# Will this change to a Trainium2 kernel pass its check?

The kernel runs 3 model parts in a row (nomic, lumina, bloom560) on the 8 cores of one Trainium2 chip. It is written with Tile and Bass and kept as a source tree under src/, which a build step joins into one file. The check builds it, runs it in the instruction-level simulator with the race detector on, and compares the outputs with a reference. The source before the change passes.

## The change

~~~diff
--- a/src/common/stream.py
+++ b/src/common/stream.py
@@ -18,6 +18,8 @@
     def hold(self, *marks):
         for m in marks:
             m.wait(self.eng)
+    def quiet(self, *posts):
+        self.hold(*posts, *(p.left for p in posts))
     def need(self, eng, *names):
         for name in names:
             for m in self.landed[name]:
--- a/src/lumina/flow.py
+++ b/src/lumina/flow.py
@@ -40,7 +40,7 @@
     l_qkv.value(core, vring, next(tiles))
     for f in maxima:
         f()
-        core.warm(core.banks.slot[1], 1)
+        core.warm(core.banks.slot[1], 2)
     turned.wait(pe)
     far.wait(v)
     att.spread_pair("l_pair")
@@ -53,14 +53,14 @@
     arrived, attended = l_att.send(core, exchange, att.scaled), core.now()
     x2 = l_out.project(core, arrived)
     projected = core.pe.mark()
-    core.stream.hold(*arrived)
+    core.stream.quiet(*arrived)
     b_cache.up(core, attended)
     marks = l_out.normalize(core, x2)
     came, next_came = l_out.share(core, exchange, marks)
     l_out.keep(core, arrived, x2)
     joined = l_out.join(core, came, next_came)
     b_att.prepare(core)
-    core.stream.hold(came)
+    core.stream.quiet(came, next_came)
     core.l_units.load(3, [projected])
     free = [*core.now(), y_came.left]
     b_att.loads(core)
@@ -72,7 +72,7 @@
     joined.wait(pe)
     l_ffn.hidden(core, core.l_units, range(EARLY))
     parts_came = l_ffn.early(core, exchange, core.dve.mark())
-    core.stream.hold(parts_came)
+    core.stream.quiet(parts_came)
     core.l_units.load(EARLY)
     steps = bloom.layer(core, exchange, parts_came, x2_came)
     between = lambda: next(steps, None)
--- a/src/lumina/fold.py
+++ b/src/lumina/fold.py
@@ -41,8 +41,9 @@
         rows, col, heads = (slice(64 * n, 64 * (n + 1)), 2, SINGLE) if single else (slice(0, 128), n, PAIR)
         accumulate(core, ps[rows, col:col + 1], [(raw[:, n, k, heads], mod0[:, k:k + 1]) for k in range(KD)])
     if single:
+        _kept(core, ps)
+    else:
         accumulate(core, ps[0:1, 64:256], [(mod0[:, k:k + 1], raw[:, 2, k, :]) for k in range(KD)])
-        _kept(core, ps)
 def _kept(core, ps):
     t, v = core.t, core.nc.vector
     core.pe.by(core.last_matmul).wait(v)
--- a/src/nomic/flow.py
+++ b/src/nomic/flow.py
@@ -23,8 +23,8 @@
     consts.load(core, region, (1e-05, 1e-06), lambda: (n_in.tables(core), n_in.early(core)))
     n_in.values(core)
     core.params = Params(core, region)
-def bulk(core, after):
-    core.stream.hold(*after)
+def bulk(core, came):
+    core.stream.quiet(came)
     n_in.late(core)
     l_in.projections(core)
 def small(core):
@@ -41,8 +41,8 @@
     came = prep.share_x(core, exchange, [core.dve.mark(), core.act.mark()])
     n_qkv.gather_single(core)
     ready = prep.tables(core)
-    bulk(core, [came, came.left])
-    rope = Rope(core, core.t["n_rope_at"], UNIT, "halves", core.banks.ring(0, 1), core.banks.ring(2))
+    bulk(core, came)
+    rope = Rope(core, core.t["n_rope_at"], UNIT, "halves", core.banks.ring(0), core.banks.ring(2))
     kinds = {"k": n_qkv.keys_a, "q": n_qkv.queries_a, "s": n_qkv.single_b}
     jobs = [kinds[kind](core, int(chunk)) for kind, chunk in ("s0", "s1", "k0", "s2", "s3", "k1", "q0", "q1", "k2", "k3")]
     for m in came.own:
@@ -57,7 +57,7 @@
     att = n_att.bound(core)
     att.lend(4, 6)
     maxima = iter(att.plan((0, 1), [lambda: l_prep.spread(core)]))
-    vring, tiles = core.banks.ring(3), iter(range(10))
+    vring, tiles = core.banks.ring(3, 1), iter(range(10))
     for i, job in enumerate(jobs[2:]):
         if i == 1:
             came.wait(pe)
@@ -85,7 +85,7 @@
     att.run()
     core.banks.unwide(att.wide)
     arrived = n_att.send(core, exchange, att.scaled)
-    core.stream.hold(arrived[-1], arrived[-1].left)
+    core.stream.quiet(arrived[-1])
     n_in.down(core, free)
     tiles = n_out.begin(core, arrived)
     core.params.turn(core.banks.slot[4])
~~~

## Review

The change touches fold.py's single branch, ring choices, warm counts and stream holds. This read of src/lumina/fold.py asks what _kept reads and for which branch the third accumulation and the _kept call were meant.

~~~text
$ cat -n src/lumina/fold.py | sed -n '1,75p'
1	from src.common.heads import PAIR, SINGLE
2	from src.common.mm import accumulate
3	from src.common.sems import Ring, Slot
4	from src.lumina import mod
5	from src.lumina.config import KD, KX
6	PARTS = ((slice(0, 2), PAIR, 0), (slice(0, 2), SINGLE, 256), (slice(2, 3), slice(0, 192), 384))
7	class Fold:
8	    FIRST = 3
9	    def __init__(self, core, came):
10	        self.core, self.came = core, came
11	        self.ring = Ring(Slot(core.t["l_fold"][:, i, :, :]) for i in range(2))
12	    def between(self, m):
13	        core = self.core
14	        if m == self.FIRST:
15	            core.mod_ready = mod.vectors(core, self.came)
16	            for eng in (core.nc.scalar, core.nc.vector):
17	                core.stream.need(eng, "l_wraw")
18	        if 0 < m - self.FIRST <= KX:
19	            self._weights(m - self.FIRST - 1)
20	    def _weights(self, k):
21	        core, t, v = self.core, self.core.t, self.core.nc.vector
22	        raw, plus = t["l_wraw"], t["l_plus"]
23	        tmp = self.ring.next()
24	        tmp.take(core.nc.scalar)
25	        mark = core.on_act(tmp.view, raw[:, :, KX + k, :], "Copy", (core.mod_ready,), scale=plus[:, 0, KX + k:KX + k + 1])
26	        mark.wait(v)
27	        for n, heads, at in PARTS:
28	            low, high = raw[:, n, k, heads], tmp.view[:, n, heads]
29	            out = t["l_wf"][:, k, at:at + (heads.stop - heads.start) * (n.stop - n.start)].rearrange("p (n c) -> p n c", n=n.stop - n.start)
30	            mark = core.dve.by(v.scalar_tensor_tensor(out, low, plus[:, 0, k:k + 1], high, core.alu.mult, core.alu.add))
31	        tmp.give(mark)
32	def biases(core, single):
33	    t, pe = core.t, core.nc.tensor
34	    raw, mod0 = t["l_wraw"], t["l_modb"]
35	    if not single:
36	        core.stream.need(pe, "l_wraw")
37	        core.mod_ready.wait(pe)
38	        core.banks.slot[6].take(pe)
39	    ps = core.banks.slot[6].view
40	    for n in range(2):
41	        rows, col, heads = (slice(64 * n, 64 * (n + 1)), 2, SINGLE) if single else (slice(0, 128), n, PAIR)
42	        accumulate(core, ps[rows, col:col + 1], [(raw[:, n, k, heads], mod0[:, k:k + 1]) for k in range(KD)])
43	    if single:
44	        accumulate(core, ps[0:1, 64:256], [(mod0[:, k:k + 1], raw[:, 2, k, :]) for k in range(KD)])
45	        _kept(core, ps)
46	def _kept(core, ps):
47	    t, v = core.t, core.nc.vector
48	    core.pe.by(core.last_matmul).wait(v)
49	    gains = [core.params.col(f"l_gain{m}") for m in range(3)]
50	    mark = core.dve.by(v.tensor_copy(t["l_bias"][:, 0, :], ps[:, 0:3]))
51	    core.dve.by(v.tensor_copy(t["l_vbias"][:, :], ps[0:1, 64:256]))
52	    mark.wait(v)
53	    for m in range(3):
54	        last = core.dve.by(v.tensor_mul(t["l_bias"][:, 1, m:m + 1], t["l_bias"][:, 0, m:m + 1], gains[m]))
55	    core.banks.slot[6].give(last)
56	    last.wait(core.nc.scalar)
57	def gate_rows(core, n):
58	    t, pe = core.t, core.nc.tensor
59	    j, out = ((2, t["l_m2"]), (5, t["l_m5"]))[n]
60	    for q in range(3):
61	        bank = core.banks.slot[(5, 7)[q % 2]]
62	        ps = bank.take(pe)
63	        for i in range(4):
64	            col = KD * j + 4 * q + i
65	            lhsT = t["l_modb"][:, col:col + 1].to_broadcast([128, 128])
66	            inst = core.nc.tensor.matmul(ps[:, 128 * i:128 * (i + 1)], lhsT=lhsT, rhs=core.c["ident"], start=True, stop=True)
67	        bank.give(core.on_act(out[:, 512 * q:512 * (q + 1)], ps, "Copy", (core.pe.by(inst),)))
~~~

The third accumulation in biases moves from the single=True call to the single=False call, while _kept stays with single=True. This read of src/nomic/flow.py asks which rings and slots rope and vring share, and what bulk and the stream holds come before.

~~~text
$ cat -n src/nomic/flow.py | sed -n '1,80p'
1	from src.bloom import cache as b_cache
2	from src.common import consts
3	from src.common.params import Params
4	from src.common.rope import Rope
5	from src.lumina import attention as l_att
6	from src.lumina import ffn as l_ffn
7	from src.lumina import fold as l_fold
8	from src.lumina import handover as l_hand
9	from src.lumina import inputs as l_in
10	from src.lumina import mod as l_mod
11	from src.lumina import prep as l_prep
12	from src.nomic import attention as n_att
13	from src.nomic import ffn as n_ffn
14	from src.nomic import finish as n_fin
15	from src.nomic import inputs as n_in
16	from src.nomic import out_proj as n_out
17	from src.nomic import prep, qkv as n_qkv
18	from src.nomic.config import MAIN, REST, UNIT
19	def begin(core, region):
20	    core.zeros_ready = core.dve.by(core.nc.vector.memset(core.t["zeros"][:, :], 0.0))
21	    core.padded = n_att.surround(core)
22	    core.pin_table()
23	    consts.load(core, region, (1e-05, 1e-06), lambda: (n_in.tables(core), n_in.early(core)))
24	    n_in.values(core)
25	    core.params = Params(core, region)
26	def bulk(core, after):
27	    core.stream.hold(*after)
28	    n_in.late(core)
29	    l_in.projections(core)
30	def small(core):
31	    for name in ("g_a", "b_a", "g_m", "b_m"):
32	        core.params.vector(f"n_{name}", core.ins[f"nomic_{name}"])
33	    l_in.vectors(core)
34	    l_in.tables(core)
35	    core.params.load(b_cache.vectors(core))
36	def layer(core, exchange):
37	    pe, v, act = core.nc.tensor, core.nc.vector, core.nc.scalar
38	    core.warm(core.banks.slot[4], 16)
39	    core.ident_ready.wait(pe)
40	    prep.turn_x(core, core.banks.ring(5, 6, 7, 3))
41	    came = prep.share_x(core, exchange, [core.dve.mark(), core.act.mark()])
42	    n_qkv.gather_single(core)
43	    ready = prep.tables(core)
44	    bulk(core, [came, came.left])
45	    rope = Rope(core, core.t["n_rope_at"], UNIT, "halves", core.banks.ring(0, 1), core.banks.ring(2))
46	    kinds = {"k": n_qkv.keys_a, "q": n_qkv.queries_a, "s": n_qkv.single_b}
47	    jobs = [kinds[kind](core, int(chunk)) for kind, chunk in ("s0", "s1", "k0", "s2", "s3", "k1", "q0", "q1", "k2", "k3")]
48	    for m in came.own:
49	        m.wait(pe)
50	    core.single.wait(pe)
51	    for job in jobs[:2]:
52	        rope.project(job)
53	    prep.turn_tables(core, core.banks.ring(2, 3), ready)
54	    core.cast()
55	    core.mark_all(pe, v)
56	    core.stream.need(pe, "w_k", "w_q")
57	    att = n_att.bound(core)
58	    att.lend(4, 6)
59	    maxima = iter(att.plan((0, 1), [lambda: l_prep.spread(core)]))
60	    vring, tiles = core.banks.ring(3), iter(range(10))
61	    for i, job in enumerate(jobs[2:]):
62	        if i == 1:
63	            came.wait(pe)
64	        rope.run(job, 1)
65	        if i == 3:
66	            single = core.dve.mark()
67	        if i > 3:
68	            single.wait(pe)
69	            core.padded.wait(pe)
70	            next(maxima)()
71	        n_qkv.value(core, vring, next(tiles))
72	    rope.flush().wait(pe)
73	    for kt in tiles:
74	        n_qkv.value(core, vring, kt)
75	        next(maxima)()
76	    came.left.wait(v)
77	    att.spread_pair("n_pair")
78	    att.take((0, 2), (4, 5, 6), 7)
79	    free = [*core.now(), came.left]
80	    n_in.up(core, free)
~~~

The stream.py lines of the diff show hold waiting every mark on self.eng, with quiet adding each post's left. This grep asks where left is set, and where biases and the posts are defined or called.

~~~text
$ grep -rnE '\.left|left=|Stream\(|biases\(|class |next_came|parts_came|def share|def early|def send|last_matmul' src
src/bloom/flow.py:7:def layer(core, exchange, parts_came, x2_came):
src/bloom/flow.py:12:    yield from b_qkv.gather_x(core, parts_came, x2_came)
src/bloom/flow.py:20:    core.stream.hold(came.left)
src/bloom/attention.py:88:        done = core.pe.by(core.last_matmul)
src/bloom/qkv.py:23:    done = core.pe.by(core.last_matmul)
src/bloom/out.py:36:    done = core.pe.by(core.last_matmul)
src/common/mm.py:5:    core.last_matmul = inst
src/common/params.py:4:class Params:
src/common/arena.py:5:class Arena:
src/common/arena.py:18:class Region:
src/common/core.py:7:class Core:
src/common/core.py:16:        self.stream, self.front = Stream(tc, nc.sync, "stream", 12, landed), Stream(tc, nc.scalar, "front", 12, landed)
src/common/banks.py:5:class Banks:
src/common/stream.py:2:class Stream:
src/common/rope.py:4:class Job:
src/common/rope.py:8:class Norm:
src/common/rope.py:11:class Rope:
src/common/attention.py:13:class Attention:
src/common/exchange.py:14:class Post:
src/common/exchange.py:16:        self.count, self.left, self.after, self.only = count, left, after, only
src/common/exchange.py:25:        self.mark.left = Mark(left, left.n)
src/common/exchange.py:51:            pool.remote_dma_fused(batch, local_sem=self.left.sem)
src/common/exchange.py:53:            pool.sem_inc(self.left.sem, max(self.own))
src/common/exchange.py:56:class Chore:
src/common/exchange.py:65:class Exchange:
src/common/exchange.py:68:    def post(self, name, moves, after=(), only=None, left=None):
src/common/exchange.py:79:        counts = {id(p.left): p.left for p in self.items if isinstance(p, Post)}
src/common/sems.py:1:class Mark:
src/common/sems.py:6:class Count:
src/common/sems.py:20:class Slot:
src/common/sems.py:30:class Ring:
src/common/glu.py:52:    core.pe.by(core.last_matmul).wait(v)
src/common/norms.py:2:class Moments:
src/nomic/flow.py:44:    bulk(core, [came, came.left])
src/nomic/flow.py:76:    came.left.wait(v)
src/nomic/flow.py:79:    free = [*core.now(), came.left]
src/nomic/flow.py:88:    core.stream.hold(arrived[-1], arrived[-1].left)
src/nomic/flow.py:113:    l_fold.biases(core, False)
src/nomic/flow.py:116:    l_fold.biases(core, True)
src/nomic/flow.py:119:    lefts = [main_came.left, rest_came.left, *(m.left for m in arrived)]
(69 lines in all)
~~~

The grep put biases(core, False) at nomic/flow.py line 113 and biases(core, True) at line 116, with left set in common/exchange.py. This read asks what runs between the two biases calls, and which banks are passed there.

~~~text
$ cat -n src/nomic/flow.py | sed -n '72,135p'
72	    rope.flush().wait(pe)
73	    for kt in tiles:
74	        n_qkv.value(core, vring, kt)
75	        next(maxima)()
76	    came.left.wait(v)
77	    att.spread_pair("n_pair")
78	    att.take((0, 2), (4, 5, 6), 7)
79	    free = [*core.now(), came.left]
80	    n_in.up(core, free)
81	    l_in.modulation(core)
82	    small(core)
83	    att.open()
84	    core.act.mark().wait(pe)
85	    att.run()
86	    core.banks.unwide(att.wide)
87	    arrived = n_att.send(core, exchange, att.scaled)
88	    core.stream.hold(arrived[-1], arrived[-1].left)
89	    n_in.down(core, free)
90	    tiles = n_out.begin(core, arrived)
91	    core.params.turn(core.banks.slot[4])
92	    core.params.ready.wait(act)
93	    scond = l_mod.condition(core)
94	    core.pin_table()
95	    l_prep.turn(core, core.banks.ring(5, 6), core.dve.mark())
96	    tiles = n_out.project(core, tiles, arrived)
97	    l_mod.matvec(core, range(5), scond)
98	    marks = n_out.normalize(core, tiles)
99	    came = n_out.send(core, exchange, marks)
100	    mod_came = l_mod.share(core, exchange, l_mod.matvec(core, range(5, 9), scond))
101	    x1 = n_out.natural(core)
102	    fold = l_fold.Fold(core, mod_came)
103	    hid = n_ffn.hidden(core, marks, came, fold.between)
104	    b_cache.load_keys(core, [core.pe.mark()])
105	    main_came, rest_came = n_ffn.sibling(core, exchange, hid)
106	    core.pin_table()
107	    x1.wait(pe)
108	    main, rest = n_ffn.own(core, main_came, rest_came)
109	    fed = core.pe.mark()
110	    y_main = n_fin.normalize(core, 0, MAIN, "main", *main)
111	    l_fold.gate_rows(core, 0)
112	    xn = l_hand.normalize(core, y_main)
113	    l_fold.biases(core, False)
114	    own = l_hand.turn(core, (core.banks.slot[4], core.banks.slot[0]), xn)
115	    near, far = l_hand.share(core, exchange, own)
116	    l_fold.biases(core, True)
117	    l_fold.gate_rows(core, 1)
118	    y_rest = n_fin.normalize(core, 1, REST, "rest", *rest)
119	    lefts = [main_came.left, rest_came.left, *(m.left for m in arrived)]
120	    core.l_padded = l_att.surround(core, exchange, [*core.now(), *lefts])
121	    y_came = n_fin.gather(core, exchange, [y_main, y_rest, far])
122	    core.l_units = l_ffn.Units(core)
123	    banks = core.banks.ring(0, 1, 2, 3)
124	    core.kt_ready = [b_cache.turn(core, banks, two) for two in range(8)][-2:]
125	    core.stream.hold(far)
126	    core.l_units.load(7, [fed, *lefts])
127	    l_in.out_projection(core, core.kt_ready)
128	    core.l_units.load(2, [*core.kt_ready, *lefts])
129	    return (*own, *near), far, y_came
~~~

The grep showed left set at src/common/exchange.py lines 16 and 25. This read asks who increments the left count, what Post and mark look like, and whether came carries a left attribute.

~~~text
$ cat -n src/common/exchange.py | sed -n '1,80p'
1	from concourse import bass
2	from src.common.sems import Mark
3	from src.common.topology import RANKS, address, die, engine_masks, rank_of
4	ROWS = 4
5	def _ones(masks):
6	    return sum(bin(m).count("1") for m in masks)
7	def _start(ap):
8	    return ap.start_partition() if str(ap.space).endswith("SB") or "SBUF" in str(ap.space) else 0
9	def _pieces(dst, src, engine, engines):
10	    at = (_start(dst) or _start(src)) // ROWS
11	    runs = sorted(range(engine, src.shape[0] // ROWS, engines), key=lambda j: ((at + j) >> 4, (at + j) & 7))
12	    first = len(runs) * engine // 16 % len(runs)
13	    return [([src[ROWS * j:ROWS * (j + 1)]], dst[ROWS * j:ROWS * (j + 1)]) for j in runs[first:] + runs[:first]]
14	class Post:
15	    def __init__(self, count, left, moves, after, only):
16	        self.count, self.left, self.after, self.only = count, left, after, only
17	        self.moves = [moves(r) for r in range(RANKS)]
18	        self._spread(16)
19	        if not self._even():
20	            self._spread(min(_ones([m]) for masks in self.masks for m in masks))
21	            assert self._even(), (self.came, self.own)
22	        count.n += max(self.came)
23	        left.n += max(self.own)
24	        self.mark = Mark(count, count.n)
25	        self.mark.left = Mark(left, left.n)
26	    def _spread(self, most):
27	        self.masks = [engine_masks(r, [(m[0], m[2].shape[0] // ROWS) for m in self.moves[r]], most, self.only) for r in range(RANKS)]
28	        self.own = [_ones(masks) for masks in self.masks]
29	        self.came = [0] * RANKS
30	        for moves, masks in zip(self.moves, self.masks):
31	            for (to, _, _), mask in zip(moves, masks):
32	                self.came[to] += _ones([mask])
33	    def _even(self):
34	        return len(set(self.came) - {0}) == 1 and len(set(self.own) - {0}) == 1
35	    def emit(self, pool, arm):
36	        r = rank_of(arm)
37	        for m in self.after:
38	            pool.wait_ge(m.count.sem, m.n)
39	        batch = []
40	        for (to, dst, src), mask in sorted(zip(self.moves[r], self.masks[r]), key=lambda m: die(m[0][0]) == die(r)):
41	            pa = address(arm, to)
42	            to_core = dict(rid=pa.rid, pnc=pa.pnc, write_sem=self.count.sem)
43	            if len(self.moves[r]) > 1:
44	                batch.append(bass.RemoteDMATransfer(dma_engine_mask=mask, srcs=[src], dsts=[bass.Dst(dst, **to_core)]))
45	                continue
46	            engines = [e for e in range(16) if mask >> e & 1]
47	            for i, e in enumerate(engines):
48	                pieces = [(s, [bass.Dst(d, **to_core)]) for s, d in _pieces(dst, src, i, len(engines))]
49	                batch.append(bass.RemoteDMATransfer(dma_engine_mask=1 << e, pieces=pieces))
50	        if batch:
51	            pool.remote_dma_fused(batch, local_sem=self.left.sem)
52	        else:
53	            pool.sem_inc(self.left.sem, max(self.own))
54	        if not self.came[r]:
55	            pool.sem_inc(self.count.sem, max(self.came))
56	class Chore:
57	    def __init__(self, count, build, after):
58	        self.count, self.build, self.after = count, build, after
59	        count.n += 1
60	        self.mark = Mark(count, count.n)
61	    def emit(self, pool, arm):
62	        for m in self.after:
63	            pool.wait_ge(m.count.sem, m.n)
64	        self.build(pool).then_inc(self.count.sem, 1)
65	class Exchange:
66	    def __init__(self, core):
67	        self.core, self.items = core, []
68	    def post(self, name, moves, after=(), only=None, left=None):
69	        p = Post(self.core.count(name), self.core.count((left or name) + "_left"), moves, list(after), only)
70	        self.items.append(p)
71	        p.mark.own = p.after
72	        return p.mark
73	    def chore(self, build, after=()):
74	        c = Chore(self.core.pool, build, list(after))
75	        self.items.append(c)
76	        return c.mark
77	    def emit(self):
78	        pool = self.core.nc.gpsimd
79	        counts = {id(p.left): p.left for p in self.items if isinstance(p, Post)}
80	        for arm in pool.switch_core_id(n=256):
~~~

The grep named src/common/banks.py line 5 for Banks. This read asks how a ring of banks is made from the slots and what wide and unwide do to them.

~~~text
$ cat -n src/common/banks.py | sed -n '1,50p'
1	from concourse import mybir
2	from src.common.sems import Ring, Slot
3	F32, BF16 = mybir.dt.float32, mybir.dt.bfloat16
4	BANK = 512
5	class Banks:
6	    def __init__(self, nc):
7	        self.all = nc.alloc_psum_tensor("psum_all", [128, 8 * BANK], F32)
8	        self.slot = [Slot(self.all[:, BANK * b:BANK * (b + 1)]) for b in range(8)]
9	    def ring(self, *numbers):
10	        return Ring([self.slot[b] for b in numbers])
11	    def wide(self, *firsts):
12	        ring = Ring([Slot(self.pair(b)) for b in firsts])
13	        ring.firsts = firsts
14	        for slot, b in zip(ring.slots, firsts):
15	            slot.give(*self.slot[b].owed, *self.slot[b + 1].owed)
16	        return ring
17	    def unwide(self, ring):
18	        for slot, b in zip(ring.slots, ring.firsts):
19	            self.slot[b].give(*slot.owed)
20	            self.slot[b + 1].give(*slot.owed)
21	    def pair(self, b):
22	        return self.all[:, BANK * b:BANK * (b + 2)].rearrange("p (b c) -> p b c", b=2)
23	def half_words(view):
24	    return view.bitcast(BF16)
~~~

Exchange lines 68 to 72 let posts share one left count through the left argument, and quiet waits on each post's left. Posts in flight together on one left count could open a semaphore race. This grep asks which posts exist and which pass left.

~~~text
$ grep -rnE '\.post\(|left=|_left' src
src/bloom/out.py:16:    return exchange.post("b_oparts", parts_to_all(t["b_oparts"], B), [mark])
src/bloom/out.py:49:    return exchange.post("b_parts", to_first(lambda r: t["b_parts"][B * r:B * (r + 1), :], t["b_parts"][0:B, :]), [mark])
src/schedule.py:16:    for m in (core.pe.mark(), core.dve.mark(), core.pool.mark(), *(c.mark() for name, c in core.counts.items() if name.endswith("_left"))):
src/common/exchange.py:68:    def post(self, name, moves, after=(), only=None, left=None):
src/common/exchange.py:69:        p = Post(self.core.count(name), self.core.count((left or name) + "_left"), moves, list(after), only)
src/nomic/finish.py:25:    return exchange.post("n_y0", moves, marks)
src/nomic/attention.py:33:    return [exchange.post("n_mix_b", moves("B", range(4)), [scaled[1]]), exchange.post("n_mix_a0", moves("A", range(2)), [scaled[3]]),
src/nomic/attention.py:34:            exchange.post("n_mix_a1", moves("A", range(2, 4)), [scaled[5]])]
src/nomic/ffn.py:44:    main = exchange.post("n_rs_main", lambda r: [(r ^ 1, t["n_rs_main"][:, :], t["n_part_main"][:, :])], marks)
src/nomic/ffn.py:49:    rest = exchange.post("n_rs_rest", lambda r: [(r ^ 1, t["n_rs_rest"][:, :], t["n_part_rest"][REST:2 * REST, :])], marks)
src/nomic/out_proj.py:71:    return exchange.post("n_x1T", lambda r: [(r ^ 1, t["n_x1T"][:, 1, :, :], t["n_x1T"][:, 0, :, :])], marks[-2:])
src/nomic/prep.py:31:    return exchange.post("n_xT", lambda r: [(r ^ 1, xT[:, 1, :, :], xT[:, 0, :, :])], marks)
src/lumina/handover.py:27:    first = exchange.post("l_xnT_pair", moves((1, 2)), ready)
src/lumina/handover.py:28:    near = exchange.post("l_xnT_near", moves((3,)))
src/lumina/handover.py:29:    far = exchange.post("l_xnT_far", moves((4, 5, 6, 7)), [first.left])
src/lumina/mod.py:20:    return exchange.post("l_mod", moves, [mark])
src/lumina/finish.py:25:    core.stored.setdefault(f"l_y1{store}", []).append(exchange.post(f"l_y1{q}", moves, [mark], FAR, "l_y1"))
src/lumina/attention.py:29:    return [exchange.post("l_mix_b", moves("B", range(8)), [scaled[1]]), exchange.post("l_mix_far", moves("A", range(4, 8)), [scaled[3]]),
src/lumina/attention.py:30:            exchange.post("l_mix_near", moves("A", range(4)), [scaled[5]])]
src/lumina/ffn.py:70:    return exchange.post("l_bparts", parts_to_all(t["l_bparts"], NEXT), [mark])
src/lumina/ffn.py:92:    return q, cols, exchange.post(f"l_rs{q}", lambda r: [(r ^ 1, t["l_rs"][:, cols], t["l_part"][:, cols])], [mark], NEAR, "l_rs")
src/lumina/out_proj.py:65:    came = exchange.post("l_h2T", lambda r: [(r ^ 1, t["l_h2T"][:, :, :], t["l_h2T_own"][:, :, :])], last)
src/lumina/out_proj.py:69:    return came, exchange.post("l_h2b", _from_first(t["l_h2b"][:, :, :], t["l_h2b_own"][:, :, :]), [narrow])
src/lumina/out_proj.py:79:    return exchange.post("l_x2b", _from_first(t["l_x2b"][:, :, :], t["l_x2b_own"][:, :, :]), [wide])
~~~

The post grep shows shared left names only at lumina/finish.py line 25 and ffn.py line 92. This read of src/nomic/qkv.py asks how value takes and gives its bank and which marks guard the copy, since vring now includes bank 1.

~~~text
$ cat -n src/nomic/qkv.py | sed -n '1,65p'
1	from src.common.heads import SINGLE
2	from src.common.mm import accumulate
3	from src.common.rope import Job
4	from src.nomic.config import HEADS, KD, OWN, T, UNIT
5	def _job(core, weights, chunk, dests):
6	    t = core.t
7	    span = slice(UNIT * chunk, UNIT * (chunk + 1))
8	    at = UNIT * (chunk % 2)
9	    pairs = [(weights[:, k, 0:128], t["n_xT"][:, chunk // 2, k, at:at + UNIT]) for k in range(KD)]
10	    tab = t["n_tabT"]
11	    return Job(pairs, tab[:, 0, span], tab[:, 1, span], [(rows, d[:, span]) for rows, d in dests])
12	def gather_single(core):
13	    t, v = core.t, core.nc.vector
14	    core.stream.need(v, "w_q", "w_k")
15	    core.single = core.dve.by(v.tensor_copy(t["n_wB"][:, :, :].rearrange("p k (n c) -> p n k c", n=2), t["n_wqkv"][:, 0:2, :, SINGLE]))
16	def keys_a(core, chunk):
17	    return _job(core, core.t["n_wqkv"][:, 1, :, :], chunk, [(slice(0, 128), core.t["n_KA"])])
18	def queries_a(core, chunk):
19	    return _job(core, core.t["n_wqkv"][:, 0, :, :], chunk, [(slice(0, 128), core.t["n_QA"])])
20	def single_b(core, chunk):
21	    q, k = core.t["n_QT"][0:64, 2, :], core.t["n_KT"][0:64, 2, :]
22	    dests = [(slice(64, 128), k)] + ([(slice(0, 64), q)] if chunk < OWN // UNIT else [])
23	    return _job(core, core.t["n_wB"][:, :, :], chunk, dests)
24	def value(core, ring, kt):
25	    t, pe = core.t, core.nc.tensor
26	    core.stream.need(pe, "w_v")
27	    bank = ring.next()
28	    ps = bank.take(pe)[:, 0:64 * HEADS]
29	    side, at = kt // 5, 128 * (kt % 5)
30	    done = core.pe.by(accumulate(core, ps, [(t["n_xT"][:, side, k, at:at + 128], t["n_wqkv"][:, 2, k, :]) for k in range(KD)]))
31	    bank.give(core.on_act(t["n_V"][:, kt, :, 0:64], ps.rearrange("p (h e) -> p h e", e=64), "Copy", (done,)))
~~~

Between the two biases calls stand handover.py's turn and share, named by nomic/flow.py lines 114 and 115. This read asks which banks they write, in case row 0 of bank 6, columns 64 to 255, is overwritten there.

~~~text
$ cat -n src/lumina/handover.py | sed -n '1,50p'
1	from src.common.banks import half_words
2	from src.common.glu import copy_out
3	from src.common.mm import transposes
4	from src.common.norms import halved, rstd, scaled, shift, stats
5	from src.lumina.config import BLOCK, EPS, KX
6	def normalize(core, y_ready):
7	    t, v = core.t, core.nc.vector
8	    mo, y = t["l_mo"][0], halved(t["n_y_main"][:, :], 2)
9	    inv = rstd(core, mo, 128, EPS, [stats(core, mo, 128, y, [y_ready])])
10	    moved = shift(core, mo, 128, inv)
11	    return [scaled(core, mo, 128, out, in_, moved, j == 0) for j, (out, in_) in enumerate(zip(halved(t["l_xn"][:, :], 2), y))]
12	def turn(core, banks, ready):
13	    t, pe, v = core.t, core.nc.tensor, core.nc.vector
14	    marks = []
15	    for j, (bank, mark) in enumerate(zip(banks, ready)):
16	        ks = slice(KX // 2 * j, KX // 2 * (j + 1))
17	        ps = half_words(bank.take(pe))[:, 0:KX // 2 * BLOCK].rearrange("p (k c) -> p k c", c=BLOCK)
18	        mark.wait(pe)
19	        done = core.pe.by(transposes(core, [(ps[:, k - ks.start, :], t["l_xn"][:, 128 * k:128 * (k + 1)]) for k in range(ks.start, ks.stop)]))
20	        marks.append(copy_out(core, j == 0, t["l_xnT"][:, 0, ks, :], ps, done))
21	        bank.give(marks[-1])
22	    return marks
23	def share(core, exchange, ready):
24	    t = core.t
25	    def moves(slots):
26	        return lambda r: [(r ^ s, t["l_xnT"][:, s, :, :], t["l_xnT"][:, 0, :, :]) for s in slots]
27	    first = exchange.post("l_xnT_pair", moves((1, 2)), ready)
28	    near = exchange.post("l_xnT_near", moves((3,)))
29	    far = exchange.post("l_xnT_far", moves((4, 5, 6, 7)), [first.left])
30	    return (first, near), far
~~~

Handover.turn uses the banks passed in (slots 4 and 0), so it does not write bank 6. The accumulate function stands in src/common/mm.py and sets last_matmul at line 5. This read asks how it sets start and stop, because the matmul groups of both biases calls share bank 6 and their order changed.

~~~text
$ cat -n src/common/mm.py | sed -n '1,20p'
1	def accumulate(core, out, pairs, start=True, stop=True, **kw):
2	    last = len(pairs) - 1
3	    for i, (lhsT, rhs) in enumerate(pairs):
4	        inst = core.nc.tensor.matmul(out, lhsT=lhsT, rhs=rhs, start=start and i == 0, stop=stop and i == last, **kw)
5	    core.last_matmul = inst
6	    return inst
7	def strided(view, k, n=8):
8	    return view.rearrange("r (c n) -> r n c", n=n)[:, k, :]
9	def transposes(core, moves):
10	    ident = core.c["ident"]
11	    for out, in_ in moves:
12	        rows = in_.shape[0]
13	        inst = core.nc.tensor.transpose(out, in_, ident[0:rows, 0:rows])
14	    return inst
~~~

In the single=True call the last matmul now writes partitions 64 to 127, and _kept waits on that one. This grep asks which documents say whether PE matmuls on different column groups complete in order.

~~~text
$ grep -rnE 'tile_position|column group|col_group|out of order|in order|zero region|pending' docs
(library or docs, not printed)
~~~

The grep pointed to docs/trainium-docs/engines/01-tensor-engine.md lines 385 to 431, where tiles by output partition may run concurrently. This read asks whether a later matmul on another column tile can complete ahead of an earlier one, which decides the _kept wait.

~~~text
$ cat -n docs/trainium-docs/engines/01-tensor-engine.md | sed -n '383,440p'
(library or docs, not printed)
~~~

The tensor-engine page, lines 405 to 406, reports from traces that one increment on the last-issued matmul also covered the earlier ones, on tiles of different length too, although the profiler's estimated ends then left program order; _kept waits on such a mark. No bank or count conflict was found in the lines read. The question for the run is whether the changed kernel passes.

## Verdict

1. Bank 1 moves from Rope to vring. nomic/qkv.py 27-31 takes the bank and gives its ACT mark. Maxima use lent pairs 4 and 6; banks.py 15 passes the marks of slots 0 and 1 to the wide pair. V is guarded by the ACT wait at nomic/flow.py 84.
2. quiet adds left waits on sync. Exchange.py 25 gives left to every post mark. The posts concerned have their own names (lumina/attention.py 29-30, out_proj.py 65 and 69, ffn.py 70); shared left names are only finish.py 25 and ffn.py 92. No partial count is met by other increments. The posts are queued before the holds that wait for them, Exchange.emit writes their instructions on the Pool queue, and no cycle was seen. The nomic holds keep the same two waits.
3. Fold writes row 0, columns 64-255 of bank 6 in the first biases call. Its operands wait at fold.py 36-37, and bank 6 is taken at 38. Until the second call the banks written are 4 and 0 (flow.py 114). start clears bits, not data. _kept waits on the last matmul; the tensor-engine page reports one increment on the last matmul covering the earlier ones. This risk weighs most and is closed.
4. Among what is still unread: core.cast and the Tile scheduler; both likely unaffected.

Forecast: passes.

## The check

~~~text
tile_stack_nomic_lumina_bloom560.py: 50 modules, 2367 lines
Relative error of output 0 in the simulator: 4.432e-03
Relative error of output 1 in the simulator: 5.046e-03
Relative error of output 2 in the simulator: 6.592e-03
1 passed
~~~

## What the pass rests on

The run passed, so bank 1 handed from vring to the attention pair (nomic/flow.py lines 60 to 85) is the point picked. This grep asks whether params.py lines between take and open put any PE wait on ACT.

~~~text
$ grep -rnE 'def |wait|take|scalar|tensor\b|pe\b' src/common/params.py
5:    def __init__(self, core, region):
7:        self.rows = region.take("param_rows", [128, 128], BF16)
8:        self.cols = region.take("param_cols", [128, 128], F32)
9:        self.raw = region.take("param_raw", [128, 128], BF16)
11:    def vector(self, name, vec):
12:        k = vec.shape[0] // 128
16:    def halves(self, name, low, high):
21:    def load(self, others=()):
23:    def turn(self, bank):
24:        core, pe, v = self.core, self.core.nc.tensor, self.core.nc.vector
25:        core.stream.need(pe, "params")
26:        ps = half_words(bank.take(pe))[:, 0:128]
27:        done = core.pe.by(transposes(core, [(ps[:, 0:self.n], self.rows[0:self.n, :])]))
28:        done.wait(v)
32:    def col(self, name, k=0, n=1):
36:    def bf16(self, name, k=0, n=1):
~~~

This grep of src/lumina/inputs.py asks the same of modulation, vectors and tables, which run at nomic/flow.py lines 81 and 82 between att.take and att.open: does any of them wait for ACT on PE?

~~~text
$ grep -rnE 'def |wait|tensor\b|pe\b|stream|front' src/lumina/inputs.py
4:def vectors(core):
10:def tables(core):
12:    core.stream.group("l_tables", [(core.t["l_cs"][:, n, s, :], core.ins[name][bass.ds(block * 128, 128), :])
14:def modulation(core):
17:        core.stream.load("l_wmod", core.t["l_wmod"][:, k:k + 4, :], view[:, k:k + 4, :])
18:def projections(core):
20:        core.stream.load("l_wraw", core.t["l_wraw"][:, i, :, :], core.ins[f"lumina_w_{n}"].rearrange("(k p) c -> p k c", p=128))
21:def out_projection(core, after):
22:    def load(rows, k, first):
23:        core.stream.load("l_wo", core.t["l_wo"][rows, k, :], core.ins["lumina_w_o"][bass.ds(first, rows.stop - rows.start), :], after)
~~~

The grepped lines of params.py showed a PE wait in turn at line 25, and the inputs.py lines showed stream loads with no PE wait. The trial takes the ACT mark off bank 1 just before att.take. Does a conflict follow?

Under the change, the tenth value tile of nomic lies in bank 1 and its ACT copy to n_V is owed on slot[1]. banks.wide joins that mark to the attention pair of banks 0 and 1, and _move takes the pair for PE before filling bank 1 with zero matmuls at attention.py line 76. Without the mark, PE likely starts these matmuls while ACT still has that copy to read, as the mark of bank 0 is an earlier rope copy and the ACT wait at nomic/flow.py line 84 comes after att.open.

~~~diff
--- a/src/nomic/flow.py
+++ b/src/nomic/flow.py
@@ -74,6 +74,7 @@
         n_qkv.value(core, vring, kt)
         next(maxima)()
     came.left.wait(v)
+    core.banks.slot[1].give()
     att.spread_pair("n_pair")
     att.take((0, 2), (4, 5, 6), 7)
     free = [*core.now(), came.left]
~~~

The race detector should report a data race in PSUM bank 1, between the zero-fill matmuls of PE in _move and the ACT copy of the last nomic value tile, which reads that bank.

~~~text
tile_stack_nomic_lumina_bloom560.py: 50 modules, 2368 lines
E   concourse.bass_interp.WorkerRaceCondition: Worker process crashed during simulation: 1 (exit code 1), 2 (exit code 1), 3 (exit code 1), 4 (exit code 1), 5 (exit code 1), 6 (exit code 1), 7 (exit code 1), 8 (exit code 1)
E   Worker 1 raised bass_rust.PsumBankConflict: PSUM bank conflict (core 0): PE WRITE(psum_all) and the earlier Activation READ(psum_all) both use PSUM bank 1, partitions 0-31, and nothing orders them: the earlier instruction is Activation instruction #35 and engine PE is only synchronized with Activation instructions through #33. Two engines may not access one 2048-byte PSUM bank within the same 32-partition quadrant at the same time, reads included and whether or not their bytes overlap (here partitions 0-127 on Activation and 0-127 on PE): the bank is one single-ported RAM per partition and the hardware does not arbitrate. On trn2 the NEFF runs to completion and NRT reports TRAINIUM_NC_ERROR_TYPE_PSUM_COLLISION (NRT_EXEC_COMPLETED_WITH_ERR, code 1004), a colliding read can return corrupted data and a colliding Activation or DVE write is mostly dropped; measured for every pairing of a PE write, an Activation read or write and a DVE read or write in one block, clean across quadrants and across banks. Order the two with a semaphore wait, or put them on different banks. (neuron-cc's s
E   Prior Instruction I-737 : ACT Activation wait:S[pe]>=44 out=[dt.bfloat16@timed_kernel/n_V_127_set+3456:[[3840, 128], [128, 3], [1, 64]]] in=[dt.float32@psum_all_set+512:[[4096, 128], [1, 192]], 0, 1, 0] func=ActivationFunctionType.Copy  update:S[act]++1 layer=timed_kernel
E   Current Instruction I-795 :  PE Matmult out=[dt.float32@psum_all_set+512:[[4096, 128], [1, 512]]] in=[dt.bfloat16@timed_kernel/zeros_95_set:[[512, 128], [1, 512]], dt.bfloat16@timed_kernel/zeros_95_set:[[512, 128], [1, 128]]] start_tensor_calc=True stop_tensor_calc=True tile_size=(128, 128) tile_position=(0, 0)  layer=timed_kernel
E   Prior READ AP: PhysicalAccessPattern(ap=[[4096, 128], [1, 192]], offset=512, dtype=dt.float32, dynamic_ap_info=None, memref='psum_all', memsetref='psum_all_set', shape_register=None, bass_ap=None)
E   Current WRITE AP: PhysicalAccessPattern(ap=[[4096, 128], [1, 512]], offset=512, dtype=dt.float32, dynamic_ap_info=None, memref='psum_all', memsetref='psum_all_set', shape_register=None, bass_ap=None)
E   Prior Instruction Traceback:
E     File "test_sim_stack_nomic_lumina_bloom560.py", line 1161, in test_tile_stack_nomic_lumina_bloom560
E       _rtest()
E     File "test_sim_stack_nomic_lumina_bloom560.py", line 867, in test_tile_stack_nomic_lumina_bloom560
E       _ret = tile_stack_nomic_lumina_bloom560_kernel(tc, ins, outs)
E     File "src/main.py:8, in tile_stack_nomic_lumina_bloom560_kernel
E       schedule__run(tc, ins, outs)
E     File "src/schedule.py:42, in schedule__run
E       lumina_flow__layer(core, exchange, *nomic_flow__layer(core, exchange))
E     File "src/nomic/flow.py:74, in nomic_flow__layer
E       nomic_qkv__value(core, vring, kt)
E     File "src/nomic/qkv.py:31, in nomic_qkv__value
E       bank.give(core.on_act(t["n_V"][:, kt, :, 0:64], ps.rearrange("p (h e) -> p h e", e=64), "Copy", (done,)))
E     File "src/common/core.py:44, in on_act
E       return self.act.by(self.nc.scalar.activation(out, in_, getattr(common_core__mybir.ActivationFunctionType, func), **kw))
E   Current Instruction Traceback:
E     File "test_sim_stack_nomic_lumina_bloom560.py", line 1161, in test_tile_stack_nomic_lumina_bloom560
E       _rtest()
E     File "test_sim_stack_nomic_lumina_bloom560.py", line 867, in test_tile_stack_nomic_lumina_bloom560
E       _ret = tile_stack_nomic_lumina_bloom560_kernel(tc, ins, outs)
E     File "src/main.py:8, in tile_stack_nomic_lumina_bloom560_kernel
E       schedule__run(tc, ins, outs)
E     File "src/schedule.py:42, in schedule__run
E       lumina_flow__layer(core, exchange, *nomic_flow__layer(core, exchange))
E     File "src/nomic/flow.py:84, in nomic_flow__layer
E       att.open()
E     File "src/common/attention.py:109, in open
E       self._move(0)
E     File "src/common/attention.py:76, in _move
E       self._fill(pair[:, 1, :], before)
E     File "src/common/attention.py:94, in _fill
E       self.core.nc.tensor.matmul(bank, lhsT=zeros[:, 0:128], rhs=zeros[:, :], start=True, stop=True)
E   (The other workers' errors are in this exception's `raised`, and on stderr.)
1 failed
~~~

## Why

In src/nomic/flow.py the change gives bank 1 to vring, so value tiles of src/nomic/qkv.py alternate between banks 3 and 1. Each tile's ACT copy to n_V leaves its mark on the bank's slot, and src/common/banks.py line 15 passes the marks of both banks to a wide pair. The change as given passed. Emptying slot[1] before att.take brought a PsumBankConflict: the PE fill reached from _move in src/common/attention.py wrote bank 1 unordered with the last value tile's ACT copy, Activation instruction #35 against a PE synchronized through #33. The runs do not isolate the quiet holds, the fold.py move or the longer warm. In these runs, the kernel held with the last mark of bank 1 passed into the attention pair, and failed once that mark was dropped.

Read before the verdict: src/lumina/fold.py:1-75, src/nomic/flow.py:1-80, src/nomic/flow.py:72-135, src/common/exchange.py:1-80, src/common/banks.py:1-50, src/nomic/qkv.py:1-65, src/lumina/handover.py:1-50, src/common/mm.py:1-20, docs/trainium-docs/engines/01-tensor-engine.md:383-440.
